# Will this change to a Trainium2 kernel pass its check?

The kernel runs 3 model parts in a row (bertb, ebf, cerebras) on the 8 cores of one Trainium2 chip. It is written with Tile and Bass and kept as a source tree under src/, which a build step joins into one file. The check builds it, runs it in the instruction-level simulator with the race detector on, and compares the outputs with a reference. The source before the change passes.

## The change

~~~diff
--- a/src/bertb/ffn.py
+++ b/src/bertb/ffn.py
@@ -1,7 +1,7 @@
 from src.bertb.config import LOC, WIDE
 from src.bertb.plan import B_DOWN, B_O
 from src.common import stream
-from src.common.mm import accumulate, pair
+from src.common.mm import accumulate, pair, warm
 from src.common.types import ACT
 from src.common.vec import column
 COLS = (slice(0, 64), slice(64, WIDE))
@@ -29,6 +29,7 @@
             accumulate(nc, ps, [(t["ones"][:, 0:m], t["rows0"][:, B_O + 384 * b : B_O + 384 * b + 384])], start=False, stop=False)
     for w in wo:
         stream.arrived(nc.tensor, s, w)
+    warm(k, 1, 12)
     nc.tensor.wait_ge(s.rx["mix0a"], 16)
     nc.tensor.wait_ge(s.rx["mix0b"], 16)
     nc.tensor.wait_ge(s.pool, n.pool)
--- a/src/bertb/norms.py
+++ b/src/bertb/norms.py
@@ -1,6 +1,6 @@
 from src.bertb.config import EPS
 from src.common import norm, transpose
-from src.common.mm import cols, halves, pair
+from src.common.mm import cols, halves, pair, warm
 from src.common.types import ALU
 from src.common.vec import column
 def stats0(k, n, ps, shift):
@@ -28,6 +28,7 @@
     stats0(k, n._replace(dve=n.dve + 4, pool=n.pool + 2), x0, True)
     nc.scalar.wait_ge(s.dve, n.dve + 8)
     norm.normalize(nc, s, t["zhat0"][:], x0, t["stat"], 128, 0)
+    warm(k, 1, 5)
     nc.tensor.wait_ge(s.dve, n.dve + 4)
     transpose.to_psum(nc, s, k.arena, t["zhat1"], t["ident"], 120, (4, 5))
     outs = [t["x1T"][:, c, 64:184] for c in range(6)]
@@ -35,6 +36,7 @@
     transpose.out_dve(nc, s, k.arena, outs, gain, bias, 120, 4)
     nc.scalar.wait_ge(s.pe, n.pe + 2)
     transpose.out_act(nc, s, k.arena, outs, gain, bias, 120, 5)
+    warm(k, 1, 7)
     nc.tensor.wait_ge(s.act, n.act + 1)
     for c in range(3):
         op = nc.tensor.transpose(k.arena.bank16(6 + c // 2, 128, 128, 128 * (c % 2)), t["zhat0"][:, 128 * c : 128 * c + 128], t["ident"][:])
--- a/src/bertb/plan.py
+++ b/src/bertb/plan.py
@@ -32,11 +32,11 @@
         ("kept", [64, 2, 480], F32, 11680),
     ]
     ffn = [
-        ("zhat0", [128, 384], BF16, 15360),
+        ("zhat0", [128, 384], BF16, 15392),
         ("zhat1", [120, D], BF16, 16896),
         ("x1T", [128, 6, WIDE], BF16, 18432),
         ("hidT", [128, 24, WIDE], BF16, 20736),
-        ("tmp0", [128, 384], F32, 15360),
+        ("tmp0", [128, 384], F32, 15392),
         ("gm_bm0", [128, 2, 384], BF16, 33024),
         ("tmp1", [120, D], F32, 29952),
     ]
--- a/src/cerebras/mlp.py
+++ b/src/cerebras/mlp.py
@@ -1,7 +1,7 @@
 from src.cerebras.config import COLS, EPS, T
 from src.cerebras.plan import B_DOWN
 from src.common import exchange, norm, stream
-from src.common.mm import accumulate, cols
+from src.common.mm import accumulate, cols, warm
 from src.common.types import ACT, ALU, F32
 from src.common.vec import column
 BANKS = (0, 5, 6, 7)
@@ -19,6 +19,7 @@
         nc.vector.wait_ge(s.pool, n.pool + 2 * i + 2)
         rows = t["xhat4"][:, i, :].rearrange("p (r c) -> p r c", r=8)
         nc.vector.tensor_scalar(rows, t["row_all"][:, :, i, 0:COLS], col(norm.MEAN), col(norm.RSTD), ALU.subtract, ALU.mult).then_inc(s.dve, 1)
+        warm(k, 1, (14, 6)[i])
         nc.tensor.wait_ge(s.dve, dve + 2)
         src = lambda c: k.arena.bank16(BANKS[2 * i + (c >= ON_DVE)], 128, 128, 128 * (c - ON_DVE if c >= ON_DVE else c))
         for c in range(12):
@@ -76,6 +77,7 @@
     nc.tensor.wait_ge(s.act, n.act)
     bias = (t["ones"][:, 0:128], t["rows2"][:, B_DOWN : B_DOWN + COLS])
     accumulate(nc, ps, [(t["ident"][:], t["row_own"][:, i, 0:COLS]), bias], stop=False)
+    warm(k, 2, (8, 4)[i])
     nc.tensor.wait_ge(s.rx["sum2" + "ab"[i]], 16)
     accumulate(nc, ps, [(t["ident"][:], t["sum_all"][:, r, i, :]) for r in range(8)], start=False).then_inc(s.pe, 1)
     nc.vector.wait_ge(s.pe, n.pe + 1)
--- a/src/cerebras/out.py
+++ b/src/cerebras/out.py
@@ -1,7 +1,7 @@
 from src.cerebras.config import COLS, head_a
 from src.cerebras.plan import B_O
 from src.common import exchange, stream
-from src.common.mm import accumulate
+from src.common.mm import accumulate, warm
 from src.common.types import F32
 def emit(k, n):
     nc, s, t = k.nc, k.s, k.t
@@ -11,6 +11,7 @@
     for i in range(2):
         accumulate(nc, bank(i), [(t["ident"][:], t["xs2"][:, i, :]), (t["ones"][:, 0:128], t["rows2"][:, B_O : B_O + COLS])], stop=False)
     stream.arrived(nc.tensor, s, w)
+    warm(k, 7, 8)
     for i in range(2):
         nc.tensor.wait_ge(s.rx["mix2a" if i == 0 else "mix2b"], 16)
         heads = [(t["mix_all"][:, 2 * j + i, 128:256], w.tensor[:, 3 * j + 1, :]) for j in range(4)]
--- a/src/cerebras/project.py
+++ b/src/cerebras/project.py
@@ -1,7 +1,7 @@
 from src.cerebras.config import SCALE, T
 from src.cerebras.plan import B_V
 from src.common import stream
-from src.common.mm import accumulate, cols
+from src.common.mm import accumulate, cols, warm
 from src.common.types import ACT, ALU
 from src.common.vec import column
 def gains(k, n):
@@ -25,6 +25,7 @@
         accumulate(nc, k.arena.bank(bank + a, 128, T), [(w.tensor[:, c, 128 * a : 128 * a + 128], t["hT"][:, c, :]) for c in range(12)]).then_inc(s.pe, 1)
 def emit(k, n):
     nc, s, t = k.nc, k.s, k.t
+    warm(k, 7, 14)
     nc.tensor.wait_ge(s.dve, n.dve)
     nc.tensor.wait_ge(s.act, n.act)
     bk, bq = cols(t["vec"], column("cerebras_b_k"), 2), cols(t["vec"], column("cerebras_b_q"), 2)
--- a/src/common/mm.py
+++ b/src/common/mm.py
@@ -4,6 +4,9 @@
         if after and i == 0:
             op.wait_op(after[0], after[1], "sem-ge")
     return op
+def warm(k, bank, n):
+    for _ in range(n):
+        k.nc.tensor.matmul(k.arena.bank(bank, 128, 512), k.t["ident"][:], k.t["ones"][:], start=True, stop=True)
 def pair(arena, bank, m):
     return arena.bank(bank, m, 1024).rearrange("p (b x) -> p b x", b=2)[:, :, 0:384]
 def halves(ap):
--- a/src/ebf/attend.py
+++ b/src/ebf/attend.py
@@ -65,10 +65,8 @@
     accumulate(nc, ps, [(t["probT"][:, h % 2, g, :], t["value_all"][:, g, HEAD * h : HEAD * h + HEAD]) for g in range(6)]).then_inc(att["av"], 1)
 def emit(k, n):
     nc, s, att, t = k.nc, k.s, k.s.att, k.t
-    nc.tensor.wait_ge(s.act, n.act)
-    nc.vector.memset(t["prob"][96:128], 0.0).then_inc(s.dve, 1)
-    nc.scalar.wait_ge(s.dve, n.dve + 1)
-    nc.tensor.wait_ge(s.dve, n.dve + 1)
+    nc.tensor.wait_ge(s.act, n.act - 5)
+    nc.scalar.wait_ge(s.pool, n.pool - 2)
     score(k, n, 0)
     score(k, n, 1)
     exponential(k, n, 0)
@@ -77,29 +75,32 @@
             exponential(k, n, h + 1)
         if h + 2 < HEADS:
             score(k, n, h + 2)
-        if h == 1:
-            conv.taps(k, n.pe, n.dve + 1, 0, 7)
+        if h == 0:
+            nc.tensor.wait_ge(s.dve, n.dve - 9)
+        elif h == 1:
+            nc.tensor.wait_ge(s.act, n.act)
+            conv.taps(k, n.pe, n.dve, 0, 7)
         elif h == 3:
-            conv.taps(k, n.pe + 2, n.dve + 2, 1, 7)
+            conv.taps(k, n.pe + 2, n.dve + 1, 1, 7)
         elif h == 5:
-            conv.taps(k, n.pe + 3, n.dve + 3, 2, 7)
+            conv.taps(k, n.pe + 3, n.dve + 2, 2, 7)
         elif h == 7:
-            conv.project(k, n.pe + 4, n.dve + 4, 0, 7)
+            conv.project(k, n.pe + 4, n.dve + 3, 0, 7)
         turn(k, n, h)
         copy(k, n, h)
         if h == 8:
-            nc.tensor.wait_ge(s.dve, n.dve + 7)
+            nc.tensor.wait_ge(s.dve, n.dve + 6)
         if h:
             product(k, n, h - 1)
     product(k, n, HEADS - 1)
     sums = t["max_sum"][:, 12:24]
     nc.vector.wait_ge(att["ex"], ATT["ex"] + HEADS)
     nc.vector.reciprocal(sums, sums).then_inc(s.dve, 1)
-    nc.vector.wait_ge(s.dve, n.dve + 8)
+    nc.vector.wait_ge(s.dve, n.dve + 7)
     nc.vector.wait_ge(att["av"], ATT["av"] + HEADS)
     mix = k.arena.bank(6, LOC, 768).rearrange("p (h e) -> p h e", h=HEADS)
     each = sums.unsqueeze(2).broadcast_to([LOC, HEADS, HEAD])
     nc.vector.tensor_tensor(t["mixn"][0:LOC, :].rearrange("p (h e) -> p h e", h=HEADS), mix, each, ALU.mult).then_inc(s.dve, 1)
-    conv.project(k, n.pe + 6, n.dve + 9, 1, 5)
-    return n._replace(pe=n.pe + 7, dve=n.dve + 12)
+    conv.project(k, n.pe + 6, n.dve + 8, 1, 5)
+    return n._replace(pe=n.pe + 7, dve=n.dve + 11)
 
--- a/src/ebf/gate.py
+++ b/src/ebf/gate.py
@@ -18,7 +18,7 @@
         if h % 6 == 0:
             stream.arrived(nc.tensor, s, w)
         if i < 4:
-            nc.tensor.wait_ge(s.dve, n.dve)
+            nc.tensor.wait_ge(s.dve, n.dve - 6)
             nc.tensor.wait_ge(s.act, n.act)
         ps, free = k.arena.bank(i % 4, 128, LOC), (s.act, n.act + i - 3) if i >= 4 else None
         weights = lambda c: w.tensor[:, c, 128 * (h % 6) : 128 * (h % 6) + 128]
@@ -29,6 +29,7 @@
     return n._replace(pe=n.pe + 26, act=n.act + 24, dve=n.dve + 5, pool=n.pool + 1)
 def sum_channels(k, n):
     k.nc.tensor.wait_ge(k.s.act, n.act + 12)
+    k.nc.tensor.wait_ge(k.s.dve, n.dve)
     ones = k.t["ones"][:, 0:128]
     accumulate(k.nc, k.arena.bank(4, 128, LOC), [(ones, k.t["uT"][:, c, :]) for c in range(12)]).then_inc(k.s.pe, 1)
 def everywhere(stat):
--- a/src/ebf/hand.py
+++ b/src/ebf/hand.py
@@ -1,5 +1,5 @@
 from src.common import exchange, norm
-from src.common.mm import halves
+from src.common.mm import halves, warm
 from src.ebf.config import EPS
 def emit(k, n):
     nc, s, t = k.nc, k.s, k.t
@@ -12,6 +12,7 @@
     nc.vector.wait_ge(s.act, n.act)
     norm.stats(nc, s, n.dve, n.pool, halves(x), t["stat"], m, 0, EPS, t["par"], shift=False)
     norm.apply(nc, s, n.dve + 3, n.pool + 2, t["xhat3"][:], x, t["stat"], m, 0)
+    warm(k, 1, 8)
     nc.tensor.wait_ge(s.dve, n.dve + 4)
     for c in range(6):
         op = nc.tensor.transpose(k.arena.bank16(0, 128, m, m * c), t["xhat3"][:, 128 * c : 128 * c + 128], t["ident"][0:m, 0:m])
--- a/src/ebf/mlp.py
+++ b/src/ebf/mlp.py
@@ -1,5 +1,5 @@
 from src.common import norm, stream, transpose
-from src.common.mm import accumulate, cols, halves, pair
+from src.common.mm import accumulate, cols, halves, pair, warm
 from src.common.types import ACT
 from src.common.vec import column
 from src.ebf.config import D, EPS, OWN
@@ -12,6 +12,7 @@
     norm.apply(nc, s, n.dve + 3, n.pool + 2, halves(t["xhat2"][:]), x, t["stat"], OWN, 0)
     nc.scalar.wait_ge(s.dve, n.dve + 4)
     nc.scalar.copy(halves(t["x2"][:]), x).then_inc(s.act, 1)
+    warm(k, 2, 8)
     nc.tensor.wait_ge(s.dve, n.dve + 4)
     transpose.to_psum(nc, s, k.arena, t["xhat2"], t["ident"], OWN, (0, 1))
     outs = [t["h2T"][:, c, :] for c in range(6)]
--- a/src/ebf/norm_in.py
+++ b/src/ebf/norm_in.py
@@ -1,5 +1,5 @@
 from src.common import norm, transpose
-from src.common.mm import cols, halves
+from src.common.mm import cols, halves, warm
 from src.common.vec import column
 from src.ebf.config import EPS, LOC
 def emit(k, n):
@@ -8,6 +8,7 @@
     nc.vector.wait_ge(s.dve, n.dve)
     norm.stats(nc, s, n.dve, n.pool, halves(x), t["stat"], LOC, 16, EPS, t["par"], shift=False)
     norm.apply(nc, s, n.dve + 3, n.pool + 2, t["xhat"][:], x, t["stat"], LOC, 16)
+    warm(k, 5, 16)
     nc.tensor.wait_ge(s.dve, n.dve + 4)
     transpose.to_psum(nc, s, k.arena, t["xhat"], t["ident"], LOC, (0, 1))
     nc.vector.wait_ge(s.pe, n.pe + 1)
--- a/src/ebf/taps.py
+++ b/src/ebf/taps.py
@@ -22,10 +22,13 @@
     k.nc.gpsimd.tensor_copy(k.t["sel"][:, 0:OWN].rearrange("p (g q) -> p g q", g=3), own(k.t["ident"][0:LOC, 0:LOC])).then_inc(k.s.pool, 1)
     return n._replace(pool=n.pool + 5)
 def late_pads(k, n):
+    k.nc.gpsimd.wait_ge(k.s.pool, n.pool)
+    k.nc.gpsimd.memset(k.t["prob"][96:128], 0.0).then_inc(k.s.pool, 1)
     k.nc.gpsimd.wait_ge(k.s.dve, n.dve)
+    k.nc.gpsimd.wait_ge(k.s.pool, n.pool + 1)
     for name in ("mT", "hid1T"):
         k.nc.gpsimd.memset(k.t[name][:, :, OWN:], 0.0).then_inc(k.s.pool, 1)
-    return n._replace(pool=n.pool + 2)
+    return n._replace(pool=n.pool + 3)
 def diagonals(k, out, first, taps):
     t, shape = k.t, [128, taps, 128]
     for c in range(12):
~~~

## Review

The change adds warm matmuls in eight files, moves zhat0 and tmp0 by 32 bytes, and loosens waits in src/ebf/attend.py and gate.py. Which files does src/ hold?

~~~text
$ wc -l src/*
     1 src/NAME
   170 src/bertb/attend.py
    15 src/bertb/config.py
    76 src/bertb/ffn.py
    41 src/bertb/load.py
    78 src/bertb/norms.py
    11 src/bertb/output.py
    61 src/bertb/plan.py
   114 src/bertb/project.py
   206 src/build.py
    39 src/cerebras/attend.py
    10 src/cerebras/config.py
    39 src/cerebras/load.py
    85 src/cerebras/mlp.py
    25 src/cerebras/out.py
     7 src/cerebras/output.py
    60 src/cerebras/plan.py
    53 src/cerebras/project.py
    33 src/common/arena.py
    44 src/common/consts.py
    29 src/common/exchange.py
     9 src/common/kernel.py
    12 src/common/mm.py
    30 src/common/norm.py
    32 src/common/sems.py
    41 src/common/stream.py
    12 src/common/transpose.py
    14 src/common/types.py
    33 src/common/vec.py
   104 src/ebf/attend.py
    15 src/ebf/config.py
    30 src/ebf/conv.py
    72 src/ebf/gate.py
    23 src/ebf/hand.py
    12 src/ebf/load.py
    72 src/ebf/merge.py
    59 src/ebf/mlp.py
    20 src/ebf/norm_in.py
     9 src/ebf/output.py
    88 src/ebf/plan.py
    68 src/ebf/project.py
    34 src/ebf/taps.py
    15 src/main.py
   121 src/schedule.py
  2122 total
~~~

The listing showed 44 files, with src/schedule.py as the likely order of stages. In which order do the stages run, and which counts does each receive?

~~~text
$ cat -n src/schedule.py | sed -n '1,80p'
1	from contextlib import ExitStack
2	from src.bertb import attend, ffn, load, norms, output, project
3	from src.bertb import plan as bertb_plan
4	from src.cerebras import attend as cer_attend
5	from src.cerebras import load as cer_load
6	from src.cerebras import mlp as cer_mlp
7	from src.cerebras import out as cer_out
8	from src.cerebras import output as cer_output
9	from src.cerebras import plan as cer_plan
10	from src.cerebras import project as cer_project
11	from src.common import arena as A
12	from src.common import consts, exchange, sems, stream, vec
13	from src.common.kernel import Kernel
14	from src.common.types import BF16, Counts
15	from src.ebf import attend as ebf_attend
16	from src.ebf import gate, hand, merge, mlp, norm_in, taps
17	from src.ebf import load as ebf_load
18	from src.ebf import output as ebf_output
19	from src.ebf import plan as ebf_plan
20	from src.ebf import project as ebf_project
21	def run(tc, ins, outs):
22	    nc = tc.nc
23	    with ExitStack() as stack:
24	        arena = A.Arena(nc, stack)
25	        t = consts.tensors(arena) | bertb_plan.tensors(arena) | ebf_plan.tensors(arena) | cer_plan.tensors(arena)
26	        shapes = {"y0": [1280, 768], "y1": [768, 768], "y1_all": [256, 768], "xpad": [264, 768], "pbpad": [12, ebf_plan.PB]}
27	        dram = {name: nc.dram_tensor(f"{name}_rows", shape, BF16) for name, shape in shapes.items()}
28	        pid = nc.sync.partition_id()
29	        units = stream.place(arena, bertb_plan.units(ins) + ebf_plan.units(ins, dram["pbpad"], pid) + cer_plan.units(ins, pid))
30	        k = Kernel(nc, sems.alloc(tc), t, units, arena, ins, dram)
31	        done = {(k.s.done, 1): [dram["y0"][:]], (k.s.done, 2): [dram["y1"][:]], (k.s.done, 3): [t["y2_all0"][:]]}
32	        rest = [x[:] for name, x in t.items() if name != "y2_all0"] + [u.tensor[:] for u in units.values()]
33	        done[k.s.done, 4] = rest + [arena.psum[:]] + [dram[x][:] for x in ("y1_all", "xpad", "pbpad")]
34	        with tc.tile_critical(name="stack", done=done):
35	            n = bertb(k, pid)
36	            n = ebf(k, n, pid)
37	            cerebras(k, n, pid)
38	        store(tc, outs, dram, t)
39	def bertb(k, pid):
40	    nc, s, t = k.nc, k.s, k.t
41	    n = Counts()
42	    consts.load_id(nc, s, t)
43	    load.first_act(k)
44	    load.first_sync(k)
45	    n = consts.emit(nc, s, n, t)
46	    load.first_pool(k)
47	    load.rows_sync(k)
48	    load.own_sync(k, pid)
49	    vec.load(nc, s, k.ins, t["vec_rows"])
50	    cer_load.columns(k, pid)
51	    ebf_load.position_bias(k)
52	    stream.load(nc, s, [u for u in k.u.values() if u.after <= bertb_plan.PE_OUT])
53	    n = project.frames(k, n)
54	    n = project.emit(k, n)
55	    n = project.half_of_b(k, n)
56	    n = vec.transpose(nc, s, n, k.arena, t["vec_rows"], t["ident"], t["vec"], 0)
57	    n = taps.gate(k, n)
58	    n = attend.emit(k, n)
59	    n = attend.send_a(k, n)
60	    attend.send_b(k)
61	    n = ffn.pads(k, n)
62	    load.late_sync(k)
63	    ebf_load.rows(k, n.pool)
64	    n = taps.merge(k, n)
65	    n = ffn.project(k, n)
66	    stream.load(nc, s, [u for u in k.u.values() if bertb_plan.PE_OUT < u.after <= ebf_plan.PE_ATTEND])
67	    n = norms.norm_a(k, n)
68	    before_up = n
69	    ffn.up(k, n)
70	    n = ffn.down(k, before_up)
71	    n = norms.norm_m1(k, n, bertb_plan.PE_END - 1)
72	    return taps.select(k, n)
73	def ebf(k, n, pid):
74	    n = norm_in.emit(k, n)
75	    n = ebf_project.keys(k, n)
76	    n = ebf_project.values(k, n)
77	    ebf_project.send(k, n)
78	    n = norms.norm_m0(k, n, bertb_plan.PE_END)
79	    output.send(k, n)
80	    n = gate.up(k, n)
~~~

The listing showed 121 lines in src/schedule.py. What do its last lines do with the stages and counts?

~~~text
$ cat -n src/schedule.py | sed -n '81,121p'
81	    n = ebf_project.queries(k, n)
82	    n = gate.scale(k, n)
83	    n = taps.late_pads(k, n)
84	    n = ebf_attend.emit(k, n)
85	    n = cer_load.zero(k, n)
86	    cer_load.rows(k, n, pid)
87	    stream.load(k.nc, k.s, [u for u in k.u.values() if u.after > ebf_plan.PE_ATTEND])
88	    n = merge.project(k, n)
89	    n = merge.emit(k, n)
90	    n = mlp.norm_m(k, n)
91	    before_up = n
92	    mlp.up(k, n)
93	    n = mlp.down(k, before_up)
94	    n = hand.emit(k, n)
95	    ebf_output.send(k, n)
96	    exchange.collect(k, "out0", output.SENDS)
97	    return n
98	def cerebras(k, n, pid):
99	    n = cer_load.masks(k, n)
100	    cer_load.residual(k, pid)
101	    n = cer_project.gains(k, n)
102	    n = cer_project.emit(k, n)
103	    n = cer_attend.emit(k, n)
104	    n = cer_out.emit(k, n)
105	    n = cer_mlp.norm_m(k, n)
106	    exchange.collect(k, "out1", ebf_output.SENDS)
107	    n = cer_mlp.up(k, n)
108	    n = cer_mlp.down(k, n)
109	    for i in range(2):
110	        n = cer_mlp.total(k, n, i)
111	        cer_output.send(k, n, i)
112	    for i in range(2):
113	        exchange.collect(k, "out2" + "ab"[i], 1)
114	    exchange.leave(k, 14, output.SENDS + ebf_output.SENDS + 2)
115	def store(tc, outs, dram, t):
116	    nc = tc.nc
117	    with tc.If(nc.partition_id() == 0):
118	        for i in range(2):
119	            nc.sync.dma_start(out=outs[i][:, :], in_=dram[f"y{i}"][:, :])
120	        for i in range(2):
121	            nc.sync.dma_start(out=outs[2][128 * i : 128 * i + 128, :], in_=t[f"y2_all{i}"][:])
~~~

The listing named src/ebf/attend.py, whose waits the change loosens. Which tiles, banks and semaphores does each part of it use?

~~~text
$ cat -n src/ebf/attend.py | sed -n '1,70p'
1	from src.bertb.plan import ATT
2	from src.common import stream
3	from src.common.mm import accumulate
4	from src.common.types import ACT, ALU, AX
5	from src.ebf import conv
6	from src.ebf.config import HEAD, HEADS, LOC
7	def rows_of(tensor, head):
8	    return tensor[64 * (head % 2) : 64 * (head % 2) + 64]
9	def score(k, n, h):
10	    nc, s, att, t = k.nc, k.s, k.s.att, k.t
11	    bias = k.u[f"ebf_bias{h // 6}"]
12	    if h % 6 == 0:
13	        stream.arrived(nc.tensor, s, bias)
14	    free = (att["ex"], ATT["ex"] + h - 1) if h >= 2 else None
15	    ps = k.arena.bank(2 * (h % 2), 128, 768)
16	    for g in range(3):
17	        window = bias.tensor[:, h % 6, 256 * g : 256 * g + 256].rearrange("p (r a i) -> p a r i", r=8, a=2)
18	        op = accumulate(nc, ps[:, 256 * g : 256 * g + 256], [(t["flip"][0:LOC, :], window)], start=g != 1, stop=False, after=None if g else free)
19	    if h % 6 == 5:
20	        op.then_inc(s.pe, 1)
21	    if h in (0, 6):
22	        nc.tensor.wait_ge(s.rx[f"key{h // 6}"], 16)
23	    for g in range(3):
24	        keys = rows_of(t["key_all"], h)[:, :, h // 2, 32 * g : 32 * g + 32].rearrange("p r (a i) -> p a r i", a=2)
25	        op = accumulate(nc, ps[:, 256 * g : 256 * g + 256], [(rows_of(t["qT"], h)[:, h // 2, :], keys)], start=False, stop=g != 0)
26	    op.then_inc(att["sc"], 1)
27	    nc.vector.wait_ge(att["sc"], ATT["sc"] + h + 1)
28	    nc.vector.tensor_reduce(t["max_sum"][:, h : h + 1], ps[0:LOC], AX.X, ALU.max, negate=True).then_inc(att["nm"], 1)
29	def exponential(k, n, h):
30	    nc, att, t = k.nc, k.s.att, k.t
31	    nc.scalar.wait_ge(att["nm"], ATT["nm"] + h + 1)
32	    if h >= 2:
33	        nc.scalar.wait_ge(att["st"], ATT["st"] + h - 1)
34	    nc.scalar.activation(
35	        out=t["prob"][0:LOC, h % 2, :], in_=k.arena.bank(2 * (h % 2), LOC, 768), func=ACT.Exp, bias=t["max_sum"][:, h : h + 1],
36	        accum_out=t["max_sum"][:, 12 + h : 13 + h],
37	    ).then_inc(att["ex"], 1)
38	def turn(k, n, h):
39	    nc, att, t = k.nc, k.s.att, k.t
40	    copied = "rc" if h % 2 else "mx"
41	    nc.tensor.wait_ge(att["ex"], ATT["ex"] + h + 1)
42	    if h >= 2:
43	        nc.tensor.wait_ge(att[copied], ATT[copied] + h // 2)
44	    for g in range(6):
45	        op = nc.tensor.transpose(k.arena.bank16(4 + h % 2, 128, 128, 128 * g), t["prob"][:, h % 2, 128 * g : 128 * g + 128], t["ident"][:])
46	    op.then_inc(att["st"], 1)
47	def copy(k, n, h):
48	    engine = k.nc.scalar if h % 2 else k.nc.vector
49	    att, t = k.s.att, k.t
50	    engine.wait_ge(att["st"], ATT["st"] + h + 1)
51	    if h >= 2:
52	        engine.wait_ge(att["av"], ATT["av"] + h - 1)
53	    dst, src = t["probT"][:, h % 2].rearrange("p g q -> p (g q)"), k.arena.bank16(4 + h % 2, 128, 768)
54	    if h % 2:
55	        k.nc.scalar.copy(dst, src).then_inc(att["rc"], 1)
56	    else:
57	        k.nc.vector.tensor_copy(dst, src).then_inc(att["mx"], 1)
58	def product(k, n, h):
59	    nc, s, att, t = k.nc, k.s, k.s.att, k.t
60	    if h in (0, 6):
61	        nc.tensor.wait_ge(s.rx[f"val{h // 6}"], 16)
62	    copied = "rc" if h % 2 else "mx"
63	    nc.tensor.wait_ge(att[copied], ATT[copied] + h // 2 + 1)
64	    ps = k.arena.bank(6, 128, HEAD, HEAD * h)
65	    accumulate(nc, ps, [(t["probT"][:, h % 2, g, :], t["value_all"][:, g, HEAD * h : HEAD * h + HEAD]) for g in range(6)]).then_inc(att["av"], 1)
66	def emit(k, n):
67	    nc, s, att, t = k.nc, k.s, k.s.att, k.t
68	    nc.tensor.wait_ge(s.act, n.act)
69	    nc.vector.memset(t["prob"][96:128], 0.0).then_inc(s.dve, 1)
70	    nc.scalar.wait_ge(s.dve, n.dve + 1)
~~~

Counts: tmp0 now spans 15392 to 16928, 32 bytes into zhat1 from 16896 (384 x 4 = 1536). When do src/bertb/norms.py lines touch tmp0, zhat0 and zhat1?

~~~text
$ cat -n src/bertb/norms.py | sed -n '1,78p'
1	from src.bertb.config import EPS
2	from src.common import norm, transpose
3	from src.common.mm import cols, halves, pair
4	from src.common.types import ALU
5	from src.common.vec import column
6	def stats0(k, n, ps, shift):
7	    nc, s, stat = k.nc, k.s, k.t["stat"]
8	    nc.vector.bn_stats(out=stat[:, 0:6], in_=ps).then_inc(s.dve, 1)
9	    nc.vector.wait_ge(s.dve, n.dve + 1)
10	    nc.vector.tensor_copy(stat[0:64, 6:12], stat[64:128, 0:6]).then_inc(s.dve, 1)
11	    nc.vector.wait_ge(s.dve, n.dve + 2)
12	    two = stat[0:64, 0:12].rearrange("p (a b) -> p a b", a=2)
13	    nc.vector.bn_aggr(out=stat[0:64, norm.MEAN : norm.VAR + 1], in_=two).then_inc(s.dve, 1)
14	    norm.rstd(nc, s, n.dve + 3, n.pool, stat, 64, 0, EPS, k.t["par"])
15	    if shift:
16	        norm.shift_op(nc, s, n.pool + 2, stat, 64, 0)
17	    nc.vector.wait_ge(s.pool, n.pool + 2 + shift)
18	    last = norm.SHIFT if shift else norm.RSTD
19	    nc.vector.tensor_copy(stat[64:128, norm.MEAN : last + 1], stat[0:64, norm.MEAN : last + 1]).then_inc(s.dve, 1)
20	def norm_a(k, n):
21	    nc, s, t = k.nc, k.s, k.t
22	    gain, bias = cols(t["vec"], column("bertb_g_a"), 6), cols(t["vec"], column("bertb_b_a"), 6)
23	    x1, x0 = pair(k.arena, 2, 120), k.arena.bank(0, 128, 384)
24	    nc.vector.wait_ge(s.pe, n.pe - 1)
25	    norm.stats(nc, s, n.dve, n.pool, x1, t["stat"], 120, 16, EPS, t["par"], shift=False)
26	    norm.apply(nc, s, n.dve + 3, n.pool + 2, halves(t["zhat1"][:]), x1, t["stat"], 120, 16)
27	    nc.vector.wait_ge(s.pe, n.pe)
28	    stats0(k, n._replace(dve=n.dve + 4, pool=n.pool + 2), x0, True)
29	    nc.scalar.wait_ge(s.dve, n.dve + 8)
30	    norm.normalize(nc, s, t["zhat0"][:], x0, t["stat"], 128, 0)
31	    nc.tensor.wait_ge(s.dve, n.dve + 4)
32	    transpose.to_psum(nc, s, k.arena, t["zhat1"], t["ident"], 120, (4, 5))
33	    outs = [t["x1T"][:, c, 64:184] for c in range(6)]
34	    nc.vector.wait_ge(s.pe, n.pe + 1)
35	    transpose.out_dve(nc, s, k.arena, outs, gain, bias, 120, 4)
36	    nc.scalar.wait_ge(s.pe, n.pe + 2)
37	    transpose.out_act(nc, s, k.arena, outs, gain, bias, 120, 5)
38	    nc.tensor.wait_ge(s.act, n.act + 1)
39	    for c in range(3):
40	        op = nc.tensor.transpose(k.arena.bank16(6 + c // 2, 128, 128, 128 * (c % 2)), t["zhat0"][:, 128 * c : 128 * c + 128], t["ident"][:])
41	        if c:
42	            op.then_inc(s.pe, 1)
43	    for b in range(2):
44	        nc.vector.wait_ge(s.pe, n.pe + 3 + b)
45	        for c in ((0, 1), (2,))[b]:
46	            for half in range(2):
47	                src = k.arena.bank16(6 + b, 128, 64, 128 * (c % 2) + 64 * half)
48	                chunk = c + 3 * half
49	                nc.vector.tensor_scalar(t["x1T"][:, chunk, 0:64], src, gain[chunk], bias[chunk], ALU.mult, ALU.add).then_inc(s.dve, 1)
50	    return n._replace(dve=n.dve + 17, pool=n.pool + 5, act=n.act + 4, pe=n.pe + 4)
51	def norm_m1(k, n, pe):
52	    nc, s, t = k.nc, k.s, k.t
53	    ps = pair(k.arena, 6, 120)
54	    nc.vector.wait_ge(s.first["bcast"], 32)
55	    nc.vector.wait_ge(s.pe, pe)
56	    norm.stats(nc, s, n.dve, n.pool, ps, t["stat"], 120, 16, EPS, t["par"], shift=False)
57	    nc.vector.wait_ge(s.dve, n.dve + 3)
58	    scale(k, n._replace(dve=n.dve + 3, pool=n.pool + 2), halves(t["tmp1"][:]), ps, halves(t["gm_bm"][:, 0, :]), t["stat"][0:120, 16:32])
59	    nc.vector.scalar_tensor_tensor(
60	        t["y0b"][:], t["tmp1"][:], t["stat"][0:120, 16 + norm.RSTD : 17 + norm.RSTD], t["gm_bm"][:, 1, :], ALU.mult, ALU.add
61	    ).then_inc(s.dve, 1)
62	    return n._replace(dve=n.dve + 5, pool=n.pool + 2)
63	def norm_m0(k, n, pe):
64	    nc, s, t = k.nc, k.s, k.t
65	    ps = k.arena.bank(4, 128, 384)
66	    nc.vector.wait_ge(s.first["bcast0"], 64)
67	    nc.vector.wait_ge(s.pe, pe)
68	    stats0(k, n, ps, False)
69	    nc.vector.wait_ge(s.dve, n.dve + 4)
70	    scale(k, n._replace(dve=n.dve + 4, pool=n.pool + 2), t["tmp0"][:], ps, t["gm_bm0"][:, 0, :], t["stat"][:, 0:16])
71	    rstd = t["stat"][:, norm.RSTD : norm.RSTD + 1]
72	    nc.vector.scalar_tensor_tensor(t["y0a"][:], t["tmp0"][:], rstd, t["gm_bm0"][:, 1, :], ALU.mult, ALU.add).then_inc(s.dve, 1)
73	    return n._replace(dve=n.dve + 6, pool=n.pool + 2)
74	def scale(k, n, tmp, ps, gain, stat):
75	    nc, s = k.nc, k.s
76	    nc.vector.scalar_tensor_tensor(tmp, ps, stat[:, norm.MEAN : norm.MEAN + 1], gain, ALU.subtract, ALU.mult).then_inc(s.dve, 1)
77	    nc.vector.wait_ge(s.dve, n.dve + 1)
78	    nc.vector.wait_ge(s.pool, n.pool)
~~~

Which tiles does src/ebf/plan.py place on the bytes of the shifted tmp0, and where does prob lie?

~~~text
$ cat -n src/ebf/plan.py | sed -n '1,80p'
1	from concourse import bass
2	from src.bertb import plan as before
3	from src.common import arena as A
4	from src.common.stream import Unit, by_chunks
5	from src.common.types import BF16, F32
6	from src.ebf.config import D, LOC, MID, OWN
7	PE_NORM = before.PE_END
8	PE_KEYS = PE_NORM + 2
9	PE_VALUES = PE_KEYS + 6
10	PE_GATE = PE_VALUES + 2
11	PE_QUERIES = PE_GATE + 26
12	PE_SCALE = PE_QUERIES + 6
13	PE_ATTEND = PE_SCALE + 1
14	PE_PROJECT = PE_ATTEND + 7
15	PE_MERGE = PE_PROJECT + 8
16	PE_NORM_M = PE_MERGE + 4
17	PE_UP = PE_NORM_M + 2
18	PE_DOWN = PE_UP + 12
19	PE_HAND = PE_DOWN + 1
20	PE_END = PE_HAND + 1
21	B_V, B_MERGE, B_DOWN = 0, 768, 1536
22	PB = 1552
23	def tensors(arena):
24	    diagonals = A.table(arena, A.DIAG, A.WORK, [("dg7", [128, 12, 7, 128], BF16, 0), ("dg3", [128, 12, 3, 128], BF16, 21504)])
25	    return diagonals | A.table(
26	        arena, A.WORK, A.END,
27	        [
28	            ("rows1", [128, 2304], BF16, 0),
29	            ("mixn", [128, D], BF16, 4608),
30	            ("mixT1", [128, 6, LOC], BF16, 6144),
31	            ("aT", [128, 12, LOC], BF16, 9632),
32	            ("uT", [128, 12, LOC], BF16, 12512),
33	            ("cT", [128, 12, LOC], BF16, 15392),
34	            ("sq", [128, 12, LOC], BF16, 18272),
35	            ("mean_g", [128, LOC], F32, 21152),
36	            ("var_g", [LOC, 2], F32, 21632),
37	            ("diag_g", [LOC, LOC], F32, 27840),
38	            ("gated", [128, 12, MID], BF16, 22112),
39	            ("pairT", [128, 12, MID], BF16, 24576),
40	            ("mT", [128, 12, 128], BF16, 15392),
41	            ("ones_f", [128, 128], F32, 27328),
42	            ("prob", [128, 2, D], BF16, 29344),
43	            ("probT", [128, 2, 6, 128], BF16, 32416),
44	            ("key_all", [128, 8, 6, OWN], BF16, 35648),
45	            ("value_all", [128, 6, D], BF16, 44864),
46	            ("xhat", [LOC, D], BF16, 54080),
47	            ("haT", [128, 6, LOC], BF16, 55616),
48	            ("hgT", [128, 6, LOC], BF16, 57056),
49	            ("key_own", [128, 6, OWN], BF16, 58496),
50	            ("value_own", [OWN, D], BF16, 59648),
51	            ("qT", [128, 6, 128], BF16, 61184),
52	            ("x2", [OWN, D], BF16, 65792),
53	            ("xhat2", [OWN, D], BF16, 67328),
54	            ("h2T", [128, 6, OWN], BF16, 68864),
55	            ("hid1T", [128, 12, 128], BF16, 18464),
56	            ("y1", [OWN, D], BF16, 61184),
57	            ("hand_all", [128, 8, 6, 32], BF16, 62720),
58	            ("max_sum", [LOC, 24], F32, 28320),
59	            ("sel", [LOC, 128], BF16, 27040),
60	            ("ha_own", [128, 6, 128], BF16, 68672),
61	            ("xhat3", [32, D], BF16, 54080),
62	            ("hand_own", [128, 6, 32], BF16, 58496),
63	        ],
64	    )
65	def units(ins, pbpad, pid):
66	    w = lambda name, c0, c1: ins[f"ebf_w_{name}"][:, c0:c1].rearrange("(k p) n -> p k n", p=128)
67	    rows = lambda name, r0, r1: ins[f"ebf_w_{name}"][r0:r1, :].rearrange("(k p) n -> p k n", p=128)
68	    out = [
69	        Unit("ebf_k", [128, 6, D], by_chunks(w("k", 0, D), 3), PE_VALUES),
70	        Unit("ebf_v", [128, 6, D], by_chunks(w("v", 0, D), 3), PE_GATE),
71	    ]
72	    for b, done in ((2, 6), (3, 12), (0, 19), (1, 26)):
73	        out.append(Unit(f"ebf_in{b}", [128, 6, D], by_chunks(w("in", D * b, D * b + D), 3), PE_GATE + done))
74	    out.append(Unit("ebf_q", [128, 6, D], by_chunks(w("q", 0, D), 3), PE_SCALE))
75	    for b in range(2):
76	        window = lambda q: bass.AP(pbpad, pid * -32 + (736 - 256 * (2 - q) + 6 * b * PB), [[1, 40], [PB, 6], [1, D]])
77	        parts = [(slice(40 * q, 40 * q + 40), window(q)) for q in range(3)]
78	        out.append(Unit(f"ebf_bias{b}", [LOC, 6, D], parts[0:2], PE_ATTEND + 2 + 4 * b, parts[2]))
79	    for b in range(2):
80	        out.append(Unit(f"ebf_out{b}", [128, 6, D], by_chunks(rows("out", D * b, D * b + D), 3), PE_PROJECT))
~~~

Line 70 of src/ebf/attend.py began the old guard. What does the rest of emit issue, by engine?

~~~text
$ cat -n src/ebf/attend.py | sed -n '66,104p'
66	def emit(k, n):
67	    nc, s, att, t = k.nc, k.s, k.s.att, k.t
68	    nc.tensor.wait_ge(s.act, n.act)
69	    nc.vector.memset(t["prob"][96:128], 0.0).then_inc(s.dve, 1)
70	    nc.scalar.wait_ge(s.dve, n.dve + 1)
71	    nc.tensor.wait_ge(s.dve, n.dve + 1)
72	    score(k, n, 0)
73	    score(k, n, 1)
74	    exponential(k, n, 0)
75	    for h in range(HEADS):
76	        if h + 1 < HEADS:
77	            exponential(k, n, h + 1)
78	        if h + 2 < HEADS:
79	            score(k, n, h + 2)
80	        if h == 1:
81	            conv.taps(k, n.pe, n.dve + 1, 0, 7)
82	        elif h == 3:
83	            conv.taps(k, n.pe + 2, n.dve + 2, 1, 7)
84	        elif h == 5:
85	            conv.taps(k, n.pe + 3, n.dve + 3, 2, 7)
86	        elif h == 7:
87	            conv.project(k, n.pe + 4, n.dve + 4, 0, 7)
88	        turn(k, n, h)
89	        copy(k, n, h)
90	        if h == 8:
91	            nc.tensor.wait_ge(s.dve, n.dve + 7)
92	        if h:
93	            product(k, n, h - 1)
94	    product(k, n, HEADS - 1)
95	    sums = t["max_sum"][:, 12:24]
96	    nc.vector.wait_ge(att["ex"], ATT["ex"] + HEADS)
97	    nc.vector.reciprocal(sums, sums).then_inc(s.dve, 1)
98	    nc.vector.wait_ge(s.dve, n.dve + 8)
99	    nc.vector.wait_ge(att["av"], ATT["av"] + HEADS)
100	    mix = k.arena.bank(6, LOC, 768).rearrange("p (h e) -> p h e", h=HEADS)
101	    each = sums.unsqueeze(2).broadcast_to([LOC, HEADS, HEAD])
102	    nc.vector.tensor_tensor(t["mixn"][0:LOC, :].rearrange("p (h e) -> p h e", h=HEADS), mix, each, ALU.mult).then_inc(s.dve, 1)
103	    conv.project(k, n.pe + 6, n.dve + 9, 1, 5)
104	    return n._replace(pe=n.pe + 7, dve=n.dve + 12)
~~~

The schedule puts gate.up, queries, gate.scale and late_pads ahead of attend. What increments does src/ebf/gate.py make, and which are its last ones on s.dve, s.act and s.pool?

~~~text
$ cat -n src/ebf/gate.py | sed -n '1,72p'
1	from src.common import stream
2	from src.common.mm import accumulate, cols
3	from src.common.types import ACT, ALU
4	from src.common.vec import column
5	from src.ebf.config import CH, EPS, LOC
6	ORDER = tuple(range(12, 24)) + tuple(range(12))
7	SUM_AT, VAR_AT = 13, 20
8	def up(k, n):
9	    nc, s, t = k.nc, k.s, k.t
10	    bias = cols(t["vec"], column("ebf_b_in"), 24)
11	    for i, h in enumerate(ORDER):
12	        if i == SUM_AT:
13	            sum_channels(k, n)
14	            center(k, n)
15	        if i == VAR_AT:
16	            variance(k, n)
17	        w = k.u[f"ebf_in{h // 6}"]
18	        if h % 6 == 0:
19	            stream.arrived(nc.tensor, s, w)
20	        if i < 4:
21	            nc.tensor.wait_ge(s.dve, n.dve)
22	            nc.tensor.wait_ge(s.act, n.act)
23	        ps, free = k.arena.bank(i % 4, 128, LOC), (s.act, n.act + i - 3) if i >= 4 else None
24	        weights = lambda c: w.tensor[:, c, 128 * (h % 6) : 128 * (h % 6) + 128]
25	        accumulate(nc, ps, [(weights(c), t["hgT"][:, c, :]) for c in range(6)], after=free).then_inc(s.pe, 1)
26	        nc.scalar.wait_ge(s.pe, n.pe + i + 1 + (i >= SUM_AT) + (i >= VAR_AT))
27	        dst = t["uT"][:, h - 12, :] if h >= 12 else t["aT"][:, h, :]
28	        nc.scalar.activation(out=dst, in_=ps, func=ACT.Gelu_apprx_tanh, bias=bias[h]).then_inc(s.act, 1)
29	    return n._replace(pe=n.pe + 26, act=n.act + 24, dve=n.dve + 5, pool=n.pool + 1)
30	def sum_channels(k, n):
31	    k.nc.tensor.wait_ge(k.s.act, n.act + 12)
32	    ones = k.t["ones"][:, 0:128]
33	    accumulate(k.nc, k.arena.bank(4, 128, LOC), [(ones, k.t["uT"][:, c, :]) for c in range(12)]).then_inc(k.s.pe, 1)
34	def everywhere(stat):
35	    return stat.unsqueeze(1).broadcast_to([128, 12, LOC])
36	def center(k, n):
37	    nc, s, t = k.nc, k.s, k.t
38	    nc.vector.wait_ge(s.pe, n.pe + SUM_AT + 1)
39	    nc.vector.tensor_scalar(t["mean_g"][:], k.arena.bank(4, 128, LOC), 1.0 / CH, None, ALU.mult).then_inc(s.dve, 1)
40	    nc.vector.wait_ge(s.dve, n.dve + 1)
41	    nc.vector.tensor_tensor(t["cT"][:], t["uT"][:], everywhere(t["mean_g"][:]), ALU.subtract).then_inc(s.dve, 1)
42	    nc.vector.wait_ge(s.dve, n.dve + 2)
43	    nc.vector.tensor_tensor(t["sq"][:], t["cT"][:], t["cT"][:], ALU.mult).then_inc(s.dve, 1)
44	def variance(k, n):
45	    nc, s, t = k.nc, k.s, k.t
46	    nc.tensor.wait_ge(s.dve, n.dve + 3)
47	    var = k.arena.bank(5, LOC, 1)
48	    accumulate(nc, var, [(t["sq"][:, c, :], t["ones"][:, 0:1]) for c in range(12)]).then_inc(s.pe, 1)
49	    nc.vector.wait_ge(s.pe, n.pe + VAR_AT + 2)
50	    nc.vector.tensor_scalar(t["var_g"][:, 0:1], var, 1.0 / CH, EPS, ALU.mult, ALU.add).then_inc(s.dve, 1)
51	    nc.gpsimd.wait_ge(s.dve, n.dve + 4)
52	    nc.gpsimd.tensor_tensor(t["var_g"][:, 1:2], t["var_g"][:, 0:1], t["par"][0:LOC, 4:5], ALU.pow).then_inc(s.pool, 1)
53	    nc.vector.wait_ge(s.pool, n.pool + 1)
54	    nc.vector.tensor_scalar(t["diag_g"][:], t["ident"][0:LOC, 0:LOC], t["var_g"][:, 1:2], None, ALU.mult).then_inc(s.dve, 1)
55	def scale(k, n):
56	    nc, s, t = k.nc, k.s, k.t
57	    nc.tensor.wait_ge(s.dve, n.dve)
58	    accumulate(nc, k.arena.bank(4, 128, LOC), [(t["ones_f"][0:LOC, :], t["diag_g"][:])]).then_inc(s.pe, 1)
59	    nc.vector.wait_ge(s.pe, n.pe + 1)
60	    nc.vector.tensor_tensor(t["cT"][:], t["cT"][:], everywhere(k.arena.bank(4, 128, LOC)), ALU.mult).then_inc(s.dve, 1)
61	    gain, bias = cols(t["vec"], column("ebf_g_s"), 12), cols(t["vec"], column("ebf_b_s"), 12)
62	    nc.vector.wait_ge(s.dve, n.dve + 1)
63	    nc.scalar.wait_ge(s.dve, n.dve + 1)
64	    for c in range(7):
65	        nc.vector.tensor_scalar(t["uT"][:, c, :], t["cT"][:, c, :], gain[c], bias[c], ALU.mult, ALU.add).then_inc(s.dve, 1)
66	    for c in range(7, 12):
67	        nc.scalar.activation(out=t["uT"][:, c, :], in_=t["cT"][:, c, :], func=ACT.Identity, bias=bias[c], scale=gain[c]).then_inc(s.act, 1)
68	    nc.vector.wait_ge(s.dve, n.dve + 8)
69	    nc.vector.wait_ge(s.act, n.act + 5)
70	    for side, edge in ((2, slice(0, 4)), (3, slice(LOC - 4, LOC))):
71	        nc.vector.tensor_scalar(t["uT"][:, :, edge], t["uT"][:, :, edge], t["par"][:, side : side + 1], None, ALU.mult).then_inc(s.dve, 1)
72	    return n._replace(pe=n.pe + 1, dve=n.dve + 10, act=n.act + 5)
~~~

late_pads in src/ebf/taps.py gains a memset of prob on gpsimd. What stands around it, and which waits does it have?

~~~text
$ cat -n src/ebf/taps.py | sed -n '1,34p'
1	from src.common.types import ALU
2	from src.common.vec import column
3	from src.ebf.config import LOC, OWN, own
4	def gate(k, n):
5	    k.nc.gpsimd.wait_ge(k.s.dve, n.dve)
6	    k.nc.gpsimd.wait_ge(k.s.pool, n.pool)
7	    b_q = k.t["vec"][:, column("ebf_b_q") : column("ebf_b_q") + 6]
8	    k.nc.gpsimd.tensor_scalar(b_q, b_q, 0.125, None, ALU.mult).then_inc(k.s.pool, 1)
9	    diagonals(k, "dg7", column("ebf_taps"), 7)
10	    return n._replace(pool=n.pool + 13)
11	def merge(k, n):
12	    mid = k.t["vec"][:, column("ebf_merge_taps") + 12 : column("ebf_merge_taps") + 24]
13	    k.nc.gpsimd.tensor_scalar(mid, mid, 1.0, None, ALU.add).then_inc(k.s.pool, 1)
14	    k.nc.gpsimd.wait_ge(k.s.pool, n.pool + 1)
15	    diagonals(k, "dg3", column("ebf_merge_taps"), 3)
16	    return n._replace(pool=n.pool + 13)
17	def select(k, n):
18	    k.nc.gpsimd.memset(k.t["ones_f"][:], 1.0).then_inc(k.s.pool, 1)
19	    for name, first in (("sel", OWN), ("ha_own", OWN), ("qT", LOC)):
20	        k.nc.gpsimd.memset(k.t[name][..., first:], 0.0).then_inc(k.s.pool, 1)
21	    k.nc.gpsimd.wait_ge(k.s.pool, n.pool + 4)
22	    k.nc.gpsimd.tensor_copy(k.t["sel"][:, 0:OWN].rearrange("p (g q) -> p g q", g=3), own(k.t["ident"][0:LOC, 0:LOC])).then_inc(k.s.pool, 1)
23	    return n._replace(pool=n.pool + 5)
24	def late_pads(k, n):
25	    k.nc.gpsimd.wait_ge(k.s.dve, n.dve)
26	    for name in ("mT", "hid1T"):
27	        k.nc.gpsimd.memset(k.t[name][:, :, OWN:], 0.0).then_inc(k.s.pool, 1)
28	    return n._replace(pool=n.pool + 2)
29	def diagonals(k, out, first, taps):
30	    t, shape = k.t, [128, taps, 128]
31	    for c in range(12):
32	        tap = t["vec"][:, first + c : first + c + 12 * (taps - 1) + 1 : 12]
33	        eye = t["ident"][:].unsqueeze(1).broadcast_to(shape)
34	        k.nc.gpsimd.tensor_tensor(t[out][:, c], eye, tap.unsqueeze(2).broadcast_to(shape), ALU.mult).then_inc(k.s.pool, 1)
~~~

The call of conv.taps and conv.project changes its dve count. Which waits do they build from n.pe and n.dve?

~~~text
$ cat -n src/ebf/conv.py | sed -n '1,30p'
1	from src.common import stream
2	from src.common.mm import accumulate, cols
3	from src.common.types import ALU
4	from src.common.vec import column
5	from src.ebf.config import MID, NEAR, TAPS
6	def taps(k, pe, dve, g, bank):
7	    nc, s, t = k.nc, k.s, k.t
8	    nc.tensor.wait_ge(s.dve, dve)
9	    for c in range(4 * g, 4 * g + 4):
10	        u = t["uT"][:, c, :].rearrange("p (g q) -> p g q", g=3)
11	        op = accumulate(nc, k.arena.bank(bank, 128, MID, MID * (c % 4)), [(t["dg7"][:, c, j, :], u[:, :, j : j + NEAR]) for j in range(TAPS)])
12	    op.then_inc(s.pe, 1)
13	    nc.vector.wait_ge(s.pe, pe + 1)
14	    chunks = slice(4 * g, 4 * g + 4)
15	    a = t["aT"][:, chunks, :].rearrange("p c (g q) -> p c g q", g=3)[:, :, :, 3:37]
16	    conv = k.arena.bank(bank, 128, 4 * MID).rearrange("p (c g q) -> p c g q", c=4, g=3)
17	    nc.vector.tensor_tensor(t["gated"][:, chunks, :].rearrange("p c (g q) -> p c g q", g=3), a, conv, ALU.mult).then_inc(s.dve, 1)
18	def project(k, pe, dve, g, bank):
19	    nc, s, t = k.nc, k.s, k.t
20	    bias = cols(t["vec"], column("ebf_b_out"), 6)
21	    nc.tensor.wait_ge(s.dve, dve)
22	    for b in range(2):
23	        stream.arrived(nc.tensor, s, k.u[f"ebf_out{b}"])
24	    for m in range(3 * g, 3 * g + 3):
25	        w = lambda c: k.u[f"ebf_out{c // 6}"].tensor[:, c % 6, 128 * m : 128 * m + 128]
26	        op = accumulate(nc, k.arena.bank(bank, 128, MID, MID * (m % 3)), [(w(c), t["gated"][:, c, :]) for c in range(12)])
27	    op.then_inc(s.pe, 1)
28	    nc.vector.wait_ge(s.pe, pe + 1)
29	    for m in range(3 * g, 3 * g + 3):
30	        nc.vector.tensor_scalar(t["pairT"][:, 6 + m, :], k.arena.bank(bank, 128, MID, MID * (m % 3)), bias[m], None, ALU.add).then_inc(s.dve, 1)
~~~

conv.py gives one s.dve increment per taps and three per project, so attend's n.dve+6, +7, +8 and return +11 match. The banks under warm are still open. The cerebras out stage gets eight warms on bank 7. Which banks does src/cerebras/out.py use around them?

~~~text
$ cat -n src/cerebras/out.py | sed -n '1,25p'
1	from src.cerebras.config import COLS, head_a
2	from src.cerebras.plan import B_O
3	from src.common import exchange, stream
4	from src.common.mm import accumulate
5	from src.common.types import F32
6	def emit(k, n):
7	    nc, s, t = k.nc, k.s, k.t
8	    w = k.u["cerebras_o"]
9	    bank = lambda i: k.arena.bank(3 + i, 128, COLS)
10	    nc.tensor.wait_ge(s.first["xs2"], 16)
11	    for i in range(2):
12	        accumulate(nc, bank(i), [(t["ident"][:], t["xs2"][:, i, :]), (t["ones"][:, 0:128], t["rows2"][:, B_O : B_O + COLS])], stop=False)
13	    stream.arrived(nc.tensor, s, w)
14	    for i in range(2):
15	        nc.tensor.wait_ge(s.rx["mix2a" if i == 0 else "mix2b"], 16)
16	        heads = [(t["mix_all"][:, 2 * j + i, 128:256], w.tensor[:, 3 * j + 1, :]) for j in range(4)]
17	        heads += [(t["mix_all"][:, r, 256 * i : 256 * i + 128], w.tensor[:, head_a(r), :]) for r in range(8)]
18	        accumulate(nc, bank(i), heads, start=False).then_inc(s.pe, 1)
19	        nc.vector.wait_ge(s.pe, n.pe + i + 1)
20	        nc.vector.bn_stats(out=t["row_own"][:, i, COLS:].bitcast(F32), in_=bank(i)).then_inc(s.dve, 1)
21	        nc.scalar.wait_ge(s.dve, n.dve + i + 1)
22	        nc.scalar.copy(t["row_own"][:, i, 0:COLS], bank(i)).then_inc(s.act, 1)
23	        nc.gpsimd.wait_ge(s.act, n.act + i + 1)
24	        exchange.gather(k, t["row_all"][:, :, i, :].bitcast(F32), t["row_own"][:, i, :].bitcast(F32), "row2" + "ab"[i], "R p f -> S p R f")
25	    return n._replace(pe=n.pe + 2, dve=n.dve + 2, act=n.act + 2)
~~~

The warms on bank 7 in cerebras out and bank 1 in cerebras norm_m follow its attention. Which banks does src/cerebras/attend.py use, with which readers and waits?

~~~text
$ cat -n src/cerebras/attend.py | sed -n '1,39p'
1	from src.cerebras.config import T
2	from src.common import exchange
3	from src.common.mm import accumulate
4	from src.common.types import ACT, ALU, AX
5	TILES = ((0, 0), (1, 0), (0, 1))
6	MASKS = (0, 2, 1)
7	def emit(k, n):
8	    nc, s, t = k.nc, k.s, k.t
9	    soft = lambda c: t["soft"][:, c : c + 1]
10	    nc.tensor.wait_ge(s.dve, n.dve)
11	    nc.tensor.wait_ge(s.act, n.act)
12	    for u, (a, i) in enumerate(TILES):
13	        q = (t["qa2"], t["qb2"])[a][:, 128 * i : 128 * i + 128]
14	        accumulate(nc, k.arena.bank(u, 128, T), [(t["ident"][:], t["mask"][:, MASKS[u], :]), (q, t["kc"][:, a, :])]).then_inc(s.pe, 1)
15	        nc.vector.wait_ge(s.pe, n.pe + u + 1)
16	        nc.vector.tensor_reduce(soft(u), k.arena.bank(u, 128, T), AX.X, ALU.max, negate=True).then_inc(s.dve, 1)
17	        nc.scalar.wait_ge(s.dve, n.dve + u + 1)
18	        nc.scalar.activation(out=t["prob2"][:, u, :], in_=k.arena.bank(u, 128, T), func=ACT.Exp, bias=soft(u), accum_out=soft(3 + u)).then_inc(s.act, 1)
19	    for u, (a, _) in enumerate(TILES):
20	        nc.vector.wait_ge(s.act, n.act + u + 1)
21	        nc.vector.reciprocal(soft(3 + u), soft(3 + u)).then_inc(s.dve, 1)
22	        nc.vector.wait_ge(s.dve, n.dve + 4 + 2 * u)
23	        nc.vector.tensor_scalar(t["prob2"][:, u, :], t["prob2"][:, u, :], soft(3 + u), None, ALU.mult).then_inc(s.dve, 1)
24	        nc.tensor.wait_ge(s.dve, n.dve + 5 + 2 * u)
25	        for i in range(2):
26	            op = nc.tensor.transpose(k.arena.bank16(5 + u, 128, 128, 128 * i), t["prob2"][:, u, 128 * i : 128 * i + 128], t["ident"][:])
27	        op.then_inc(s.pe, 1)
28	        nc.scalar.wait_ge(s.pe, n.pe + 4 + u)
29	        nc.scalar.copy(t["prob2T"][:, u].rearrange("p i q -> p (i q)"), k.arena.bank16(5 + u, 128, T)).then_inc(s.act, 1)
30	    for u, (a, _) in enumerate(TILES):
31	        nc.tensor.wait_ge(s.act, n.act + 4 + u)
32	        values = lambda i: t["vc"][:, i, 128 * a : 128 * a + 128]
33	        accumulate(nc, k.arena.bank(u, 128, 128), [(values(i), t["prob2T"][:, u, i, :]) for i in range(2)]).then_inc(s.pe, 1)
34	        nc.vector.wait_ge(s.pe, n.pe + 7 + u)
35	        nc.vector.tensor_copy(t["mix_own"][:, 128 * u : 128 * u + 128], k.arena.bank(u, 128, 128)).then_inc(s.dve, 1)
36	    for part, sem, dve in ((slice(0, 256), "mix2a", 11), (slice(256, 384), "mix2b", 12)):
37	        nc.gpsimd.wait_ge(s.dve, n.dve + dve)
38	        exchange.gather(k, t["mix_all"][:, :, part], t["mix_own"][:, part], sem, "R p f -> S p R f")
39	    return n._replace(pe=n.pe + 9, dve=n.dve + 12, act=n.act + 6)
~~~

Cerebras attention's DVE still reads bank 1 for mix_own. Left open, and weighed as low: cerebras norm_m's warm on bank 1 against the mix_own copy of DVE, ordered likely through mix2a and mix2b. Does the changed kernel pass the check?

## Verdict

1. The change adds warm matmuls, moves zhat0 and tmp0 by 32 bytes, moves the prob memset to gpsimd, and loosens gate and attend waits.
2. tmp0 now spans 15392 to 16928. uT ends at 12512+2880=15392, so gate's early ACT writes clear it. The overlap with zhat1 (16896) is ordered by norm_m0's s.pe wait; cT is written by DVE after its s.dve wait.
3. Gate's n.dve-6 lies before norm_m0's six increments and after values. norm_m0 reads bank 4, and sum_channels now waits n.dve before writing it.
4. Attend: n.act-5 covers gate.up and queries. n.dve-9 covers the cT multiply reading bank 4, before turn 0. At h=1, n.act and n.dve cover uT. Removing one DVE increment is matched: +6, +7, +8, return +11.
5. prob memset is pool increment n.pool-2; ACT waits for it, later memsets wait n.pool+1, and PE follows att ex. Variance's s.dve wait orders it after tmp1 and hidT users.
6. Warm bank in cerebras out: 7 (attend's s.act wait). No live accumulation shares it.
7. Weightiest: cerebras norm_m bank 1 against DVE's mix_own read. PE waited mix2a, sent after dve 11; own-send inclusion is open, likely ordered.

Forecast: passes.

## The check

~~~text
tile_stack_bertb_ebf_cerebras.py: 42 modules, 1977 lines
Relative error of output 0 in the simulator: 3.541e-03
Relative error of output 1 in the simulator: 5.658e-03
Relative error of output 2 in the simulator: 6.332e-03
1 passed
~~~

## What the pass rests on

The check passed, with relative errors up to 6.332e-03. Gate now starts without norm_m0's six s.dve increments, and the new wait in sum_channels is what orders bank 4 after norm_m0's reads. Does taking away that wait alone bring a race on bank 4?

The wait for s.dve n.dve in sum_channels (src/ebf/gate.py) guards bank 4. norm_m0 in src/bertb/norms.py reads that bank on DVE, and the loosened n.dve-6 in gate.up lies before those reads. The remaining wait, s.act n.act+12, follows ACT's Gelu writes of uT, whose chain holds no increment of norm_m0. Without the guard PE writes the channel sums into bank 4 with nothing ordering it after the DVE reads, so the race detector should stop the run.

~~~diff
--- a/src/ebf/gate.py
+++ b/src/ebf/gate.py
@@ -29,7 +29,6 @@
     return n._replace(pe=n.pe + 26, act=n.act + 24, dve=n.dve + 5, pool=n.pool + 1)
 def sum_channels(k, n):
     k.nc.tensor.wait_ge(k.s.act, n.act + 12)
-    k.nc.tensor.wait_ge(k.s.dve, n.dve)
     ones = k.t["ones"][:, 0:128]
     accumulate(k.nc, k.arena.bank(4, 128, LOC), [(ones, k.t["uT"][:, c, :]) for c in range(12)]).then_inc(k.s.pe, 1)
 def everywhere(stat):
~~~

The likely result is a data race: a RaceCondition in PSUM bank 4 between PE's matmul of sum_channels and a DVE read in norm_m0, either bn_stats in stats0 or scalar_tensor_tensor in scale.

~~~text
tile_stack_bertb_ebf_cerebras.py: 42 modules, 1976 lines
E   concourse.bass_interp.WorkerRaceCondition: Worker process crashed during simulation: 1 (exit code 1), 2 (exit code 1), 3 (exit code 1), 4 (exit code 1), 5 (exit code 1), 6 (exit code 1), 7 (exit code 1), 8 (exit code 1)
E   Worker 1 raised bass_rust.PsumBankConflict: PSUM bank conflict (core 0): PE WRITE(psum) and the earlier DVE READ(psum) both use PSUM bank 4, partitions 0-31, and nothing orders them: the earlier instruction is DVE instruction #137 and engine PE is only synchronized with DVE instructions through #132. Two engines may not access one 2048-byte PSUM bank within the same 32-partition quadrant at the same time, reads included and whether or not their bytes overlap (here partitions 0-127 on DVE and 0-127 on PE): the bank is one single-ported RAM per partition and the hardware does not arbitrate. On trn2 the NEFF runs to completion and NRT reports TRAINIUM_NC_ERROR_TYPE_PSUM_COLLISION (NRT_EXEC_COMPLETED_WITH_ERR, code 1004), a colliding read can return corrupted data and a colliding Activation or DVE write is mostly dropped; measured for every pairing of a PE write, an Activation read or write and a DVE read or write in one block, clean across quadrants and across banks. Order the two with a semaphore wait, or put them on different banks. (neuron-cc's scheduler fences such pairs, in a p
E   Prior Instruction I-1901 : DVE TensorScalarPtr wait:S[dve]>=80 out=[dt.float32@timed_kernel/tmp0_130_set:[[384, 128], [1, 384]]] in=[dt.float32@psum_set+2048:[[4096, 128], [1, 384]], dt.float32@timed_kernel/stat_103_set+12:[[32, 128], [1, 1]], dt.bfloat16@timed_kernel/gm_bm0_131_set:[[768, 128], [1, 384]]] op0=AluOpType.subtract reverse0=False op1=AluOpType.mult reverse1=False apply_transpose=False is_tensor_scalar_addr=False is_scalar_tensor_tensor=True is_tensor_tensor_scan=False negate_second_output=False  update:S[dve]++1 layer=timed_kernel
E   Current Instruction I-2792 :  PE Matmult wait:S[act]>=74 out=[dt.float32@psum_set+2048:[[4096, 128], [1, 120]]] in=[dt.bfloat16@timed_kernel/uT_139_set:[[1440, 128], [1, 120]], dt.bfloat16@timed_kernel/ones_96_set:[[512, 128], [1, 128]]] start_tensor_calc=True stop_tensor_calc=False tile_size=(128, 128) tile_position=(0, 0)  layer=timed_kernel
E   Prior READ AP: PhysicalAccessPattern(ap=[[4096, 128], [1, 384]], offset=2048, dtype=dt.float32, dynamic_ap_info=None, memref='psum', memsetref='psum_set', shape_register=None, bass_ap=None)
E   Current WRITE AP: PhysicalAccessPattern(ap=[[4096, 128], [1, 120]], offset=2048, dtype=dt.float32, dynamic_ap_info=None, memref='psum', memsetref='psum_set', shape_register=None, bass_ap=None)
E   Prior Instruction Traceback:
E     File "test_sim_stack_bertb_ebf_cerebras.py", line 1161, in test_tile_stack_bertb_ebf_cerebras
E       _rtest()
E     File "test_sim_stack_bertb_ebf_cerebras.py", line 867, in test_tile_stack_bertb_ebf_cerebras
E       _ret = tile_stack_bertb_ebf_cerebras_kernel(tc, ins, outs)
E     File "src/main.py:15, in tile_stack_bertb_ebf_cerebras_kernel
E       schedule__run(tc, ins, outs)
E     File "src/schedule.py:36, in schedule__run
E       n = schedule__ebf(k, n, pid)
E     File "src/schedule.py:78, in schedule__ebf
E       n = bertb_norms__norm_m0(k, n, bertb_plan__PE_END)
E     File "src/bertb/norms.py:72, in bertb_norms__norm_m0
E       bertb_norms__scale(k, n._replace(dve=n.dve + 4, pool=n.pool + 2), t["tmp0"][:], ps, t["gm_bm0"][:, 0, :], t["stat"][:, 0:16])
E     File "src/bertb/norms.py:78, in bertb_norms__scale
E       nc.vector.scalar_tensor_tensor(tmp, ps, stat[:, common_norm__MEAN : common_norm__MEAN + 1], gain, common_types__ALU.subtract, common_types__ALU.mult).then_inc(s.dve, 1)
E   Current Instruction Traceback:
E     File "test_sim_stack_bertb_ebf_cerebras.py", line 1161, in test_tile_stack_bertb_ebf_cerebras
E       _rtest()
E     File "test_sim_stack_bertb_ebf_cerebras.py", line 867, in test_tile_stack_bertb_ebf_cerebras
E       _ret = tile_stack_bertb_ebf_cerebras_kernel(tc, ins, outs)
E     File "src/main.py:15, in tile_stack_bertb_ebf_cerebras_kernel
E       schedule__run(tc, ins, outs)
E     File "src/schedule.py:36, in schedule__run
E       n = schedule__ebf(k, n, pid)
E     File "src/schedule.py:80, in schedule__ebf
E       n = ebf_gate__up(k, n)
E     File "src/ebf/gate.py:13, in ebf_gate__up
E       ebf_gate__sum_channels(k, n)
E     File "src/ebf/gate.py:33, in ebf_gate__sum_channels
E       common_mm__accumulate(k.nc, k.arena.bank(4, 128, ebf_config__LOC), [(ones, k.t["uT"][:, c, :]) for c in range(12)]).then_inc(k.s.pe, 1)
E     File "src/common/mm.py:3, in common_mm__accumulate
E       op = nc.tensor.matmul(out, lhsT, rhs, start=start and i == 0, stop=stop and i == len(pairs) - 1)
E   (The other workers' errors are in this exception's `raised`, and on stderr.)
1 failed
~~~

## Why

In src/ebf/gate.py, up now waits on s.dve for n.dve - 6, which leaves out the six increments of norm_m0 in src/bertb/norms.py. norm_m0 reads PSUM bank 4 on DVE and sum_channels writes it from PE; the change adds a wait for n.dve between them. The changed kernel passed. With only that wait removed, worker 1 raised PsumBankConflict on bank 4: the read was DVE instruction #137, and PE was synchronized with DVE only through #132. The runs do not isolate the moved tmp0, the prob memset, the waits in attend or the warm matmuls. In these runs, sum_channels' write to bank 4 held where PE had waited on s.dve past norm_m0's reads, and failed where PE's waits on s.dve stopped short of them.

Read before the verdict: src/schedule.py:1-80, src/schedule.py:81-121, src/ebf/attend.py:1-70, src/bertb/norms.py:1-78, src/ebf/plan.py:1-80, src/ebf/attend.py:66-104, src/ebf/gate.py:1-72, src/ebf/taps.py:1-34, src/ebf/conv.py:1-30, src/cerebras/out.py:1-25, src/cerebras/attend.py:1-39.
